# Will this change to a Trainium2 kernel pass its check?

The kernel runs 3 model parts in a row (f5, fnetb, gmlpl) on the 8 cores of one Trainium2 chip. It is written with Tile and Bass and kept as a source tree under src/, which a build step joins into one file. The check builds it, runs it in the instruction-level simulator with the race detector on, and compares the outputs with a reference. The source before the change passes.

## The change

~~~diff
--- a/src/f5/config.py
+++ b/src/f5/config.py
@@ -5,6 +5,6 @@
 EPS = 1e-6
 SCALE = 0.125
 PER_CORE = D // CORES
-WARM_MOD, WARM_ROPE, WARM_MIX, WARM_NORM, WARM_END = 60, 14, 30, 16, 12
+WARM_MOD, WARM_ROPE, WARM_MIX, WARM_NORM, WARM_END = 80, 14, 30, 16, 12
 WARM_TOP = 3
 
--- a/src/f5/front.py
+++ b/src/f5/front.py
@@ -13,25 +13,24 @@
     norms.append(first.tile(1))
     first.scale(0, norms[0])
     spread = rope.spread(nc, s, b)
+    norms.append(first.tile(2))
     first.scale(1, norms[1])
-    norms.append(first.tile(2))
-    first.scale(2, norms[2])
-    norms.append(first.tile(3))
-    first.scale(3, norms[3])
     free = rope.turn(nc, arena, s, b, consts, spread)
     cols.turn(nc, s, arena.bank16(2, cols.n), consts)
+    outs = [arena.bank(bank, 6, at=384) for bank in (0, 1)]
+    s.wait(nc.tensor, silu)
+    halves = [modulate.product(nc, s, b, outs[0], 0)]
+    norms.append(first.tile(3))
+    for a in (2, 3, 4):
+        first.scale(a, norms[a])
+        norms += [first.tile(a + 2)] if a < 4 else []
     first.turn(0, {2: cols.ready, 6: free[0], 7: free[1]})
     for a in (1, 2, 3):
         first.turn(a)
-    outs = [arena.bank(bank, 6, at=384) for bank in (6, 7)]
-    s.wait(nc.tensor, silu)
-    halves = [modulate.product(nc, s, b, outs[0], 0)]
-    norms += [first.tile(4), first.tile(5)]
-    first.scale(4, norms[4])
     halves.append(modulate.product(nc, s, b, outs[1], 1))
     own = modulate.own(nc, s, b, outs, halves, early.col("b_mod", 0, 6))
     first.scale(5, norms[5])
-    first.turn(4, {6: own, 7: own})
+    first.turn(4, {0: own})
     first.turn(5)
     consts.fill_rest(nc, s)
     s.keep(*b.w_mod.all(), b.silu[:, :], b.silu16[:, :], *b.x.all(), b.stats[:, :, :, :], b.mv[:, :, :], b.rstd[:, :, :], b.nbias[:, :, :],
--- a/src/f5/modulate.py
+++ b/src/f5/modulate.py
@@ -14,9 +14,8 @@
             last = nc.tensor.matmul(out[:, j : j + 1], b.w_mod[k][:, j * 128 : (j + 1) * 128], b.silu16[:, k : k + 1], start=k == first, stop=k == first + KD // 2 - 1)
     return s.up("pe", last)
 def own(nc, s, b, outs, marks, bias):
-    s.wait(nc.vector, marks[0])
+    s.wait(nc.vector, marks[1])
     s.wait(nc.vector, s.up("dve", nc.vector.tensor_tensor(b.mod_own[:, :], outs[0], bias, ALU.add)))
-    s.wait(nc.vector, marks[1])
     return s.up("dve", nc.vector.tensor_tensor(b.mod_own[:, :], outs[1], b.mod_own[:, :], ALU.add), b.mod_own[:, :])
 def flat(b):
     return b.mod[:, :, :].rearrange("p r c -> p (r c)")
~~~

## Review

The diff moves the modulation product's outputs from banks 6 and 7 to banks 0 and 1 at offset 384 in src/f5/front.py, and changes the waits in own. What does the whole of front.py do around the hunk, and what are first, cols, free and arena there?

~~~text
$ cat -n src/f5/front.py | sed -n '1,60p'
1	from concourse import mybir
2	from src.f5 import modulate, rope
3	from src.f5.config import KT
4	from src.f5.ln1 import FirstNorm
5	ALU = mybir.AluOpType
6	def run(nc, arena, s, b, consts, early, cols):
7	    consts.fill(nc, s)
8	    early.turn(nc, s, arena.bank16(0, early.n), consts, consts.ready)
9	    s.wait(nc.gpsimd, consts.filled)
10	    first = FirstNorm(nc, arena, s, b, consts)
11	    norms = [first.tile(0)]
12	    silu = modulate.silu_cond(nc, s, b, early)
13	    norms.append(first.tile(1))
14	    first.scale(0, norms[0])
15	    spread = rope.spread(nc, s, b)
16	    first.scale(1, norms[1])
17	    norms.append(first.tile(2))
18	    first.scale(2, norms[2])
19	    norms.append(first.tile(3))
20	    first.scale(3, norms[3])
21	    free = rope.turn(nc, arena, s, b, consts, spread)
22	    cols.turn(nc, s, arena.bank16(2, cols.n), consts)
23	    first.turn(0, {2: cols.ready, 6: free[0], 7: free[1]})
24	    for a in (1, 2, 3):
25	        first.turn(a)
26	    outs = [arena.bank(bank, 6, at=384) for bank in (6, 7)]
27	    s.wait(nc.tensor, silu)
28	    halves = [modulate.product(nc, s, b, outs[0], 0)]
29	    norms += [first.tile(4), first.tile(5)]
30	    first.scale(4, norms[4])
31	    halves.append(modulate.product(nc, s, b, outs[1], 1))
32	    own = modulate.own(nc, s, b, outs, halves, early.col("b_mod", 0, 6))
33	    first.scale(5, norms[5])
34	    first.turn(4, {6: own, 7: own})
35	    first.turn(5)
36	    consts.fill_rest(nc, s)
37	    s.keep(*b.w_mod.all(), b.silu[:, :], b.silu16[:, :], *b.x.all(), b.stats[:, :, :, :], b.mv[:, :, :], b.rstd[:, :, :], b.nbias[:, :, :],
38	           b.cs[:, :, :, :], b.cos2[:, :, :], b.sin2[:, :, :], by="pe act dve pool")
39	    s.keep(*arena.banks(*range(8)), by="pe act dve")
~~~

Lines 8, 22 and 26 of src/f5/front.py show early.turn on bank 0, cols.turn on bank 2 and the products' outputs; FirstNorm comes from src/f5/ln1.py by line 4. Which banks do tile, scale and turn in FirstNorm touch, and what do their waits and the dictionary argument order?

~~~text
$ cat -n src/f5/ln1.py | sed -n '1,70p'
1	from src.common.norm import Norm
2	from src.f5.config import EPS, KD, KT
3	BY_DVE = (5,)
4	class FirstNorm:
5	    def __init__(self, nc, arena, s, b, consts):
6	        self.nc, self.arena, self.s, self.b, self.consts = nc, arena, s, b, consts
7	        self.ready = [None] * KT
8	    def tile(self, a):
9	        nc, s, b = self.nc, self.s, self.b
10	        norm = Norm(nc, s, EPS, b.stats[:, a, :, :], b.mv[:, a, :], b.rstd[:, a, :], self.consts.minus_half[:, :])
11	        for j in range(2):
12	            norm.part(j, b.x[a][:, j * 512 : (j + 1) * 512])
13	        norm.finish()
14	        return norm
15	    def scale(self, a, norm):
16	        b = self.b
17	        if a in BY_DVE:
18	            self.ready[a] = norm.by_dve(b.x[a], b.x[a])
19	        else:
20	            norm.bias(b.nbias[:, a, :])
21	            self.ready[a] = norm.by_act(b.x[a], b.x[a], b.nbias[:, a, :])
22	    def turn(self, a, free={}):
23	        nc, s, b = self.nc, self.s, self.b
24	        s.wait(nc.tensor, self.ready[a])
25	        for k in range(KD):
26	            s.wait(nc.tensor, free.get(k))
27	            out = self.arena.bank16(k, 128, at=a * 128)
28	            last = nc.tensor.transpose(out, b.x[a][:, k * 128 : (k + 1) * 128], self.consts.eye)
29	        return s.up("pe", last)
~~~

Line 26 of src/f5/front.py calls arena.bank with an offset of 384, and the diff changes src/f5/modulate.py around own. What do product, silu_cond and own in modulate.py read, write and wait on before and after the hunk?

~~~text
$ cat -n src/f5/modulate.py | sed -n '1,60p'
1	from concourse import mybir
2	from src.f5.config import KD
3	ALU, ACTF = mybir.AluOpType, mybir.ActivationFunctionType
4	def silu_cond(nc, s, b, cols):
5	    cond = cols.col("cond", 0, KD)
6	    s.wait(nc.scalar, cols.ready)
7	    s.wait(nc.vector, s.up("act", nc.scalar.activation(b.silu[:, :], cond, ACTF.Tanh, scale=0.5)))
8	    s.wait(nc.vector, s.up("dve", nc.vector.tensor_scalar(b.silu[:, :], b.silu[:, :], 1.0, 0.5, ALU.add, ALU.mult)))
9	    return s.up("dve", nc.vector.tensor_tensor(b.silu16[:, :], b.silu[:, :], cond, ALU.mult))
10	def product(nc, s, b, out, half):
11	    first = half * KD // 2
12	    for j in range(6):
13	        for k in range(first, first + KD // 2):
14	            last = nc.tensor.matmul(out[:, j : j + 1], b.w_mod[k][:, j * 128 : (j + 1) * 128], b.silu16[:, k : k + 1], start=k == first, stop=k == first + KD // 2 - 1)
15	    return s.up("pe", last)
16	def own(nc, s, b, outs, marks, bias):
17	    s.wait(nc.vector, marks[0])
18	    s.wait(nc.vector, s.up("dve", nc.vector.tensor_tensor(b.mod_own[:, :], outs[0], bias, ALU.add)))
19	    s.wait(nc.vector, marks[1])
20	    return s.up("dve", nc.vector.tensor_tensor(b.mod_own[:, :], outs[1], b.mod_own[:, :], ALU.add), b.mod_own[:, :])
21	def flat(b):
22	    return b.mod[:, :, :].rearrange("p r c -> p (r c)")
23	def one_plus(nc, s, b):
24	    pair = b.mod[:, :, :].rearrange("p r c -> p (r c)").rearrange("p (m k) -> p m k", k=KD)
25	    for m in (1, 4):
26	        last = s.up("dve", nc.vector.tensor_scalar_add(pair[:, m, :], pair[:, m, :], 1.0))
27	    return last
28	def turn_gates(nc, s, b, consts, out):
29	    s.wait(nc.vector, s.up("pe", nc.tensor.transpose(out, flat(b), consts.eye32)))
30	    return s.up("dve", nc.vector.tensor_copy(b.modT[:, :], out), b.modT[:, :])
31	def gates(nc, b, scratch):
32	    nc.sync.dma_start(out=scratch[:, :], in_=b.modT[:, :])
33	    for i, m in enumerate((2, 5)):
34	        row = scratch[8 * m : 8 * m + 8, :].rearrange("k p -> (k p)")
35	        nc.sync.dma_start(out=b.gates[:, i, :], in_=row.partition_broadcast(b.gates.shape[0]))
~~~

Lines 8, 22 and 26 of src/f5/front.py name arena.bank16, arena.bank and early.turn. Where in src/ are bank, bank16, turn, up, wait and keep defined?

~~~text
$ grep -rnE 'def (bank|bank16|banks|turn|up|wait|keep|spread|tile|scale|fill|warm)\b|WARM_|class ' src
src/gmlpl/norm.py:3:from src.gmlpl.config import EPS, ROWS, WARM_HEADS
src/gmlpl/norm.py:14:    pulse.end(norm.by_dve(g.xn[:, :], x), WARM_HEADS)
src/gmlpl/config.py:6:WARM_HEADS, WARM_STATS, WARM_PARTS = 16, 14, 16
src/gmlpl/gate.py:3:from src.gmlpl.config import EPS, KF, KT, T, WARM_STATS
src/gmlpl/gate.py:47:    warm(nc, arena, consts, 4, WARM_STATS)
src/gmlpl/plan.py:3:class Buffers:
src/schedule.py:10:from src.f5.config import BLOCK, D, WARM_END, WARM_MIX, WARM_MOD
src/schedule.py:14:from src.fnetb.config import WARM_END as FN_WARM_END
src/schedule.py:15:from src.fnetb.config import WARM_SHARE, WARM_SPREAD, WARM_STEP
src/schedule.py:21:from src.gmlpl.config import MINE, WARM_PARTS
src/schedule.py:83:            keep_warm(nc, arena, sections, consts, 7, WARM_MOD, cols=128, at=384)
src/schedule.py:102:        keep_warm(nc, arena, sections, consts, 4, WARM_MIX)
src/schedule.py:111:            keep_warm(nc, arena, sections, consts, 6, WARM_END)
src/schedule.py:125:                keep_warm(nc, arena, sections, consts, 2, FN_WARM_END)
src/schedule.py:131:                        pulse = Pulse(nc, arena, s, consts, 0, WARM_STEP)
src/schedule.py:132:                        pulse.end(norm2.second_norm(nc, s, f, consts, 0, f.nx16[:, :], stream, pulse), WARM_SHARE)
src/schedule.py:138:                keep_warm(nc, arena, sections, consts, 6, WARM_SPREAD)
src/schedule.py:144:                pulse = Pulse(nc, arena, s, consts, 0, WARM_STEP)
src/schedule.py:159:            keep_warm(nc, arena, sections, consts, 0, WARM_PARTS)
src/common/norm.py:3:class Norm:
src/common/warm.py:1:def warm(nc, arena, consts, bank, n, cols=400, at=0):
src/common/warm.py:12:class Pulse:
src/common/section.py:3:class Section:
src/common/section.py:6:    def up(self, line, ins, *final):
src/common/section.py:14:    def wait(self, engine, *marks):
src/common/section.py:18:    def keep(self, *tensors, by):
src/common/section.py:27:class Sections:
src/common/arena.py:9:class Region:
src/common/arena.py:17:class Arena:
src/common/arena.py:26:    def bank(self, b, cols=BANK, rows=128, at=0):
src/common/arena.py:29:    def bank16(self, b, cols=2 * BANK, rows=128, at=0):
src/common/arena.py:32:    def banks(self, *numbers):
src/common/stream.py:2:class Stream:
src/common/consts.py:18:class Consts:
src/common/consts.py:39:    def fill(self, nc, s):
src/common/columns.py:2:class Columns:
src/common/columns.py:13:    def turn(self, nc, s, out, consts, wait=None):
src/common/pieces.py:3:class Rows:
src/common/pieces.py:15:class Cols:
src/fnetb/config.py:6:WARM_NORM, WARM_END, WARM_STEP, WARM_SHARE, WARM_SPREAD = 15, 12, 5, 4, 10
(66 lines in all)
~~~

FirstNorm.turn writes bank k at 16-bit column a*128 for each k, and product writes six columns at 384. The first product moves ahead of turn(0), and b.w_mod is read in it. What do lines 28 to 106 of src/schedule.py, where keep_warm uses bank 7 at 384 and WARM_MOD, run around the front, and who loads w_mod?

~~~text
$ cat -n src/schedule.py | sed -n '28,106p'
28	    cs = [(b.cs[:, i, 2 * a : 2 * a + 2, :], chunks(ins["f5_" + n][256 * (2 - a) : 256 * (3 - a), :])) for i, n in enumerate(("cos", "sin")) for a in range(3)]
29	    names = [("b_q", "f5_b_q"), ("b_k", "f5_b_k"), ("b_v", "f5_b_v")] + [(f"{v}_a{i}", f"fnetb_{v}_a{i}") for i in (0, 1) for v in "gb"] + [("g_g", "gmlpl_g_a0"), ("g_b", "gmlpl_b_a0")]
30	    names += [("b_up", "f5_b_up"), ("b_up0", "fnetb_b_m0up"), ("b_up1", "fnetb_b_m1up")]
31	    stream.load([*consts.early(nc), x[0], x[1]])
32	    stream.together([early.load("cond", ins["f5_cond"][0, :]), early.load("b_mod", ins["f5_b_mod"])], nc.scalar)
33	    stream.together(cs)
34	    stream.together([cols.load(name, ins[src]) for name, src in names], nc.scalar)
35	    w_mod = b.w_mod.loads(ins["f5_w_mod"])
36	    stream.load([w_mod[0], x[2], w_mod[1]])
37	    stream.load([(dst[:, :, :], chunks(ins["f5_w_" + n])) for n, dst in (("q", b.wq), ("k", b.wk), ("v", b.wv))])
38	    stream.load(consts.late(nc))
39	def own_rows(b, ins, me):
40	    return [(b.x_own[BLOCK * i : BLOCK * (i + 1), :], ins["f5_x"][bass.ds(me * BLOCK + 256 * (2 - i), BLOCK), :]) for i in range(3)]
41	def blocks_of(out, rows, n):
42	    return [(out[256 * (n - 1 - k) : 256 * (n - k), :].rearrange("(c i) d -> i c d", i=BLOCK), rows[BLOCK * k : BLOCK * (k + 1), :, :]) for k in range(n)]
43	def y0_stores(out, b, x):
44	    late = out[256:, 0:768].rearrange("(b c u p) d -> b u c p d", b=2, c=8, u=2)
45	    shared = [(late[1 - j // 2, j % 2], x[:, j, :]) for j in range(4)]
46	    return shared + [(out[0:256, 0:768].rearrange("(c i) d -> i c d", i=BLOCK), b.y0[:, :, :])] + blocks_of(out[:, 768:], b.y0_rest, 3)
47	def gmlp_loads(stream, g, own, ins, me):
48	    w = ins["gmlpl_w_in0"]
49	    for row in (g.bv, g.bpos, g.bout):
50	        stream.tc.nc.gpsimd.memset(row[:, :], 0.0)
51	    wp = ins["gmlpl_w_pos0"].rearrange("(c u q) t -> u c q t", c=8, u=2)
52	    bp = ins["gmlpl_b_pos0"].rearrange("(c u q) o -> o u c q", c=8, u=2)
53	    stream.together([(g.wp_rows[:, u, :], wp[u]) for u in range(2)])
54	    stream.load([(g.w_v[:, :, :], chunks(w[:, bass.ds(me * MINE + 3072, MINE)])), (g.w_u[:, :, :], chunks(w[:, bass.ds(me * MINE, MINE)]))])
55	    stream.load([(g.bv[0:1, :], ins["gmlpl_b_in0"][bass.ds(me * MINE + 3072, MINE)].unsqueeze(0))])
56	    stream.load([own.load("b_u", ins["gmlpl_b_in0"][bass.ds(me * MINE, MINE)])])
57	    stream.load([(dst[:, :], ins["gmlpl_" + n].partition_broadcast(128)) for n, dst in (("g_s0", g.gs), ("b_s0", g.bs))])
58	    stream.together([(g.bpos[0:1, u * 128 : (u + 1) * 128], bp[:, u]) for u in range(2)])
59	    stream.load([(g.w_out[:, :, :], chunks(ins["gmlpl_w_out0"])), (g.bout[0:1, :], ins["gmlpl_b_out0"].unsqueeze(0))])
60	def run(tc, ins, outs):
61	    nc = tc.nc
62	    ins = {k: v[(slice(None),) * len(v.shape)] for k, v in ins.items()}
63	    outs = [v[:, :] for v in outs]
64	    arena = Arena(nc, 206 * K)
65	    const = Region(*ZONES["const"])
66	    consts = Consts(arena, const)
67	    early = Columns(arena, const, "early", [("cond", 8), ("b_mod", 6)])
68	    parts = [("b_q", 1), ("b_k", 1), ("b_v", 1)] + [(f"{v}_a{i}", 6) for i in (0, 1) for v in "gb"]
69	    cols = Columns(arena, const, "vectors", parts + [("g_g", 8), ("g_b", 8), ("b_up", 16), ("b_up0", 12), ("b_up1", 12)])
70	    own = Columns(arena, const, "own", [("b_u", 3)])
71	    b = Buffers(arena, ZONES)
72	    f = FnetBuffers(arena, ZONES)
73	    g = GmlpBuffers(arena, ZONES, 36 * K)
74	    sections, stream = Sections(tc), Stream(tc)
75	    scratch = nc.dram_tensor("gate_rows", [48, 128], F32)
76	    weights = [loads.weights(f, ins, i) for i in range(2)]
77	    with tc.manual_schedule(engines=set(ORDERED)):
78	        first_loads(nc, stream, b, early, cols, consts, ins)
79	        with open_to(tc, b.mod[:, :, :]) as cc:
80	            with sections.open("front", "pe act dve pool") as s:
81	                front.run(nc, arena, s, b, consts, early, cols)
82	            gather_columns(cc, b.mod, b.mod_own)
83	            keep_warm(nc, arena, sections, consts, 7, WARM_MOD, cols=128, at=384)
84	        with open_to(tc, b.mixR[:, :, :]) as cc:
85	            stream.hold()
86	            stream.load(b.w_o.loads(ins["f5_w_o"]) + b.w_up.loads(ins["f5_w_up"]) + b.w_down.loads(ins["f5_w_down"]))
87	            with sections.open("project", "pe act dve pool") as s:
88	                project.run(nc, arena, s, b, cols, consts, stream)
89	            nc.gpsimd.memset(b.rows[:, :], 0.0)
90	            stream.together([(b.rows[0:1, n * D : (n + 1) * D], ins[w].unsqueeze(0)) for n, w in enumerate(("f5_b_o", "f5_b_down"))])
91	            modulate.gates(nc, b, scratch)
92	            me = nc.sync.partition_id()
93	            stream.together(own_rows(b, ins, me))
94	            with sections.open("attention", "pe act dve pool") as s:
95	                attention.attend(nc, arena, b, consts, cols, s, project.late)
96	            stream.together(loads.token_tables(f, ins, me, 2 * (me // 2) + (me + 1) % 2))
97	            stream.hold()
98	            stream.load(weights[0])
99	            scatter_columns(cc, b.mixR, b.mixT)
100	        with sections.open("permute", "pool") as s:
101	            tables.permute(nc, s, f)
102	        keep_warm(nc, arena, sections, consts, 4, WARM_MIX)
103	        with open_to(tc, f.x0[:, :, :], f.xp[64:, :], sems=2) as cc:
104	            with sections.open("tail", "pe act dve pool") as s:
105	                tail.run(nc, arena, s, b, consts, cols, stream)
106	            nc.gpsimd.memset(f.rows[:, :], 0.0)
~~~

Lines 26 and 29 of src/common/arena.py define bank and bank16, which place the moved outputs and the transposes. What bytes does the offset select in each, and what unit is BANK?

~~~text
$ cat -n src/common/arena.py | sed -n '1,40p'
1	from concourse import mybir
2	F32, BF16 = mybir.dt.float32, mybir.dt.bfloat16
3	BANK = 512
4	def nbytes(shape, dtype):
5	    n = 4 if dtype == F32 else 2
6	    for s in shape[1:]:
7	        n *= s
8	    return (n + 31) // 32 * 32
9	class Region:
10	    def __init__(self, at, size):
11	        self.at, self.end, self.next = at, at + size, at
12	    def take(self, shape, dtype):
13	        at = self.next
14	        self.next += nbytes(shape, dtype)
15	        assert self.next <= self.end, f"region overflows by {self.next - self.end} bytes"
16	        return at
17	class Arena:
18	    def __init__(self, nc, size):
19	        self.nc = nc
20	        block = nc.alloc_sbuf_tensor("arena", [128, size], mybir.dt.uint8)
21	        self.base, self.size = nc.lookup_mloc(block).addr, size
22	        self.psum = [nc.alloc_psum_tensor(f"banks{i}", [128, 2 * BANK], F32) for i in range(4)]
23	    def place(self, name, at, shape, dtype=BF16):
24	        assert 0 <= at and at + nbytes(shape, dtype) <= self.size, (name, at)
25	        return self.nc.alloc_sbuf_tensor_at(name, list(shape), dtype, offset=self.base + at)
26	    def bank(self, b, cols=BANK, rows=128, at=0):
27	        at += (b % 2) * BANK
28	        return self.psum[b // 2][:rows, at : at + cols]
29	    def bank16(self, b, cols=2 * BANK, rows=128, at=0):
30	        at += (b % 2) * 2 * BANK
31	        return self.psum[b // 2][:, :].bitcast(BF16)[:rows, at : at + cols]
32	    def banks(self, *numbers):
33	        return [self.psum[i][:, :] for i in sorted({b // 2 for b in numbers})]
~~~

Lines 15 and 21 of src/f5/front.py call rope.spread and rope.turn, and free[0] and free[1] guard banks 6 and 7 in turn(0). Which banks, engines and waits do spread and turn use, and does either touch bank 0 or 1?

~~~text
$ cat -n src/f5/rope.py | sed -n '1,60p'
1	from concourse import mybir
2	from src.f5.config import BLOCK, BLOCKS, E, KT, T
3	ALU, ACTF = mybir.AluOpType, mybir.ActivationFunctionType
4	HALF = T // 2
5	def by_position(x):
6	    return x.rearrange("p (c b i) -> p c b i", b=BLOCKS, i=BLOCK)
7	def by_row(x):
8	    return x.rearrange("p (b c i) -> p c b i", b=BLOCKS, i=BLOCK)
9	def spread(nc, s, b):
10	    marks = []
11	    for t, two in enumerate((b.cos2, b.sin2)):
12	        src = b.cs[:, t, :, :].unsqueeze(3).unsqueeze(2).broadcast_to([128, KT, 2, 32, 2])
13	        marks.append(s.up("pool", nc.gpsimd.tensor_copy(two[:, :, :].rearrange("p a (h i u) -> p a h i u", h=2, u=2), src)))
14	    return marks
15	def turn(nc, arena, s, b, consts, marks):
16	    free = []
17	    for t, (two, dst) in enumerate(((b.cos2, b.cosT), (b.sin2, b.sinT))):
18	        out = arena.bank16(6 + t, T)
19	        s.wait(nc.tensor, marks[t])
20	        for a in range(KT):
21	            last = nc.tensor.transpose(out[:, a * 128 : (a + 1) * 128], two[:, a, :], consts.eye)
22	        s.wait(nc.scalar, s.up("pe", last))
23	        free.append(s.up("act", nc.scalar.copy(by_position(dst[:, :]), by_row(out)), dst[:, :]))
24	    return free
~~~

Line 6 of src/common/section.py defines up and line 14 defines wait, and the change drops one wait on marks[0] in own. How are semaphores counted and waited for, and what does keep do?

~~~text
$ cat -n src/common/section.py | sed -n '1,60p'
1	from contextlib import contextmanager
2	LINES = ("pe", "act", "dve", "pool", "dma")
3	class Section:
4	    def __init__(self, sems):
5	        self.sems, self.count, self.done, self.kept = sems, dict.fromkeys(sems, 0), {}, []
6	    def up(self, line, ins, *final):
7	        step = 16 if line == "dma" else 1
8	        self.count[line] += step
9	        ins.then_inc(self.sems[line], step)
10	        mark = (self.sems[line], self.count[line])
11	        if final:
12	            self.done.setdefault(mark, []).extend(final)
13	        return mark
14	    def wait(self, engine, *marks):
15	        for mark in marks:
16	            if mark is not None:
17	                engine.wait_ge(*mark)
18	    def keep(self, *tensors, by):
19	        self.kept.append((tensors, by))
20	    def close(self):
21	        for line, n in self.count.items():
22	            if n:
23	                self.done.setdefault((self.sems[line], n), [])
24	        for tensors, by in self.kept:
25	            for line in by.split():
26	                self.done[(self.sems[line], self.count[line])].extend(tensors)
27	class Sections:
28	    def __init__(self, tc):
29	        self.tc, self.turn = tc, dict.fromkeys(LINES, 0)
30	        self.sems = {line: [tc.alloc_semaphore(f"{line}_{i}") for i in range(2)] for line in LINES}
31	    @contextmanager
32	    def open(self, name, lines):
33	        sems = {}
34	        for line in lines.split():
35	            sems[line] = self.sems[line][self.turn[line] % 2]
36	            self.turn[line] += 1
37	        s = Section(sems)
38	        with self.tc.tile_critical(name=name, done=s.done):
39	            yield s
40	            s.close()
~~~

Line 23 of src/f5/rope.py shows the Activation copy that frees banks 6 and 7. Bytes of product and transposes in bank 0 are apart. Open hazards: early's reads of bank 0 against the earlier product, the reordered norms, the accumulate flags in a shared bank. From early.turn in front.py: which engine reads bank 0 in turn of src/common/columns.py, and what is ready?

~~~text
$ cat -n src/common/columns.py | sed -n '1,40p'
1	from src.common.arena import BF16, F32
2	class Columns:
3	    def __init__(self, arena, region, name, parts):
4	        self.first, n = {}, 0
5	        for part, rows in parts:
6	            self.first[part], n = n, n + rows
7	        self.n = n
8	        self.rows = arena.place(name + "_rows", region.take([128, 128], BF16), [n, 128], BF16)
9	        self.cols = arena.place(name + "_cols", region.take([128, n], F32), [128, n], F32)
10	    def load(self, name, vector):
11	        first, n = self.first[name], vector.shape[0] // 128
12	        return (self.rows[first : first + n, :], vector.rearrange("(k p) -> k p", p=128))
13	    def turn(self, nc, s, out, consts, wait=None):
14	        s.wait(nc.tensor, wait)
15	        s.wait(nc.vector, s.up("pe", nc.tensor.transpose(out, self.rows[:, :], consts.eye[0 : self.n, 0 : self.n])))
16	        self.ready = s.up("dve", nc.vector.tensor_copy(self.cols[:, :], out))
17	        s.keep(self.rows[:, :], self.cols[:, :], by=" ".join(line for line in s.sems if line in ("pe", "dve", "act")))
18	    def col(self, name, k=0, n=1):
19	        at = self.first[name] + k
20	        return self.cols[:, at : at + n]
~~~

Lines 10 to 21 of src/f5/ln1.py build Norm and call part, finish, bias, by_act and by_dve, whose order the change alters by moving tile(2) ahead of scale(1). Which engines, waits and scratch do these methods in src/common/norm.py use, and does any depend on the call order?

~~~text
$ cat -n src/common/norm.py | sed -n '1,60p'
1	from concourse import mybir
2	ALU, ACTF = mybir.AluOpType, mybir.ActivationFunctionType
3	class Norm:
4	    def __init__(self, nc, s, eps, parts, mv, rstd, minus_half):
5	        self.nc, self.s, self.eps = nc, s, eps
6	        self.parts, self.mv, self.rstd, self.minus_half = parts, mv, rstd, minus_half
7	    def part(self, j, x):
8	        self.last = self.s.up("dve", self.nc.vector.bn_stats(out=self.parts[:, j, :], in_=x))
9	    def finish(self):
10	        nc, s, mv = self.nc, self.s, self.mv
11	        s.wait(nc.vector, self.last)
12	        s.wait(nc.vector, s.up("dve", nc.vector.bn_aggr(out=mv[:, 0:2], in_=self.parts)))
13	        s.wait(nc.gpsimd, s.up("dve", nc.vector.tensor_scalar_add(mv[:, 1:2], mv[:, 1:2], self.eps)))
14	        self.ready = s.up("pool", nc.gpsimd.tensor_tensor(self.rstd, mv[:, 1:2], self.minus_half, ALU.pow))
15	    def by_dve(self, out, x, mark=True):
16	        self.s.wait(self.nc.vector, self.ready)
17	        ins = self.nc.vector.tensor_scalar(out, x, self.mv[:, 0:1], self.rstd, ALU.subtract, ALU.mult)
18	        return self.s.up("dve", ins)
19	    def bias(self, out):
20	        self.s.wait(self.nc.vector, self.ready)
21	        self.biased = self.s.up("dve", self.nc.vector.tensor_scalar(out, self.mv[:, 0:1], -1.0, self.rstd, ALU.mult, ALU.mult))
22	    def by_act(self, out, x, bias):
23	        self.s.wait(self.nc.scalar, self.biased)
24	        return self.s.up("act", self.nc.scalar.activation(out, x, ACTF.Identity, bias=bias, scale=self.rstd))
~~~

Line 14 of src/f5/modulate.py sets start and stop per column, and now transposes write bank 0 between the product and the read in own. What do the pages in docs say of start, of zeroing and of other data in the same PSUM bank?

~~~text
$ grep -rnE 'start=|start flag|zero region|pending|same bank|accumulation group' docs
(library or docs, not printed)
~~~

Lines 13 and 14 of docs/trainium-docs/memories/02-psum.md say that start=True clears has_written bits and no data, in the bank of its output and for the quadrants written; the norm methods use per-tile scratch and only earlier marks. Still open is WARM_MOD at 80, from the config hunk. How do keep_warm and warm use the count, and which section's semaphores do they raise?

~~~text
$ grep -rnE 'def keep_warm|  warm\(|range\(n\)|def warm|sections\.open\(|matmul\(.*consts|bank\(bank, cols|w_mod|keep\(out|up\("pe", last' src
src/gmlpl/total.py:8:            nc.tensor.matmul(out, consts.ones[:, 0:16], g.bout[:, at], start=True, stop=False)
src/gmlpl/total.py:14:            mark = s.up("pe", nc.tensor.matmul(out, consts.stack, g.recv[u][:, at], start=False, stop=True))
src/gmlpl/project.py:11:        turned = s.up("pe", last)
src/gmlpl/project.py:29:        s.wait(nc.scalar, s.up("pe", nc.tensor.matmul(out, consts.ones[:, :], g.bv[:, :], start=False, stop=True)))
src/gmlpl/project.py:42:        s.wait(nc.scalar, s.up("pe", last))
src/gmlpl/gate.py:8:        nc.tensor.matmul(out, consts.ones[:, :], g.bpos[:, :], start=True, stop=False)
src/gmlpl/gate.py:29:                s.wait(nc.vector, s.up("pe", last))
src/gmlpl/gate.py:42:            s.wait(engine, s.up("pe", last))
src/gmlpl/gate.py:47:    warm(nc, arena, consts, 4, WARM_STATS)
src/main.py:5:    spec = {"f5_w_mod": cols, "f5_b_mod": (EVERY,)}
src/schedule.py:35:    w_mod = b.w_mod.loads(ins["f5_w_mod"])
src/schedule.py:36:    stream.load([w_mod[0], x[2], w_mod[1]])
src/schedule.py:42:    return [(out[256 * (n - 1 - k) : 256 * (n - k), :].rearrange("(c i) d -> i c d", i=BLOCK), rows[BLOCK * k : BLOCK * (k + 1), :, :]) for k in range(n)]
src/schedule.py:80:            with sections.open("front", "pe act dve pool") as s:
src/schedule.py:87:            with sections.open("project", "pe act dve pool") as s:
src/schedule.py:94:            with sections.open("attention", "pe act dve pool") as s:
src/schedule.py:100:        with sections.open("permute", "pool") as s:
src/schedule.py:104:            with sections.open("tail", "pe act dve pool") as s:
src/schedule.py:108:            with sections.open("vectors0", "pe act") as s:
src/schedule.py:123:                with sections.open(f"fnet{i}", "pe act dve pool") as s:
src/schedule.py:130:                    with sections.open("between", "pe dve pool") as s:
src/schedule.py:134:                with sections.open("residual", "pool") as s:
src/schedule.py:136:                with sections.open("vectors1", "pe act") as s:
src/schedule.py:143:            with sections.open("own", "pe dve pool") as s:
src/schedule.py:148:        with sections.open("wpos", "pe dve pool") as s:
src/schedule.py:151:            with sections.open("project", "pe act dve") as s:
src/schedule.py:157:            with sections.open("gate", "pe act dve pool") as s:
src/schedule.py:163:            with sections.open("total", "pe act dve") as s:
src/common/warm.py:1:def warm(nc, arena, consts, bank, n, cols=400, at=0):
src/common/warm.py:2:    out = arena.bank(bank, cols, at=at)
src/common/warm.py:3:    for _ in range(n):
src/common/warm.py:4:        last = nc.tensor.matmul(out, consts.eye, consts.all[:, 0:cols], start=True, stop=True)
src/common/warm.py:6:def keep_warm(nc, arena, sections, consts, bank, n, **where):
src/common/warm.py:9:    with sections.open("warm", "pe") as s:
src/common/pieces.py:7:        self.parts = [arena.place(f"{name}_{i}", region.take(shape, dtype), shape, dtype) for i in range(n)]
src/common/pieces.py:19:        self.parts = [arena.place(f"{name}_{i}", region.take(shape, dtype), shape, dtype) for i in range(n)]
src/fnetb/norm1.py:16:        turned = s.up("pe", last)
src/fnetb/mix.py:10:        done = s.up("pe", last)
src/fnetb/mix.py:29:        s.wait(nc.vector, s.up("pe", last))
src/fnetb/layer.py:10:    warm(nc, arena, consts, 2, WARM_NORM)
(62 lines in all)
~~~

The last grep gave warm.py lines 2 to 4, where the count sets the number of closed matmuls into one bank, and line 9, which opens a PE section; lines 5, 7 and 8 were not printed. The reads of bank 0, the norms and the dropped wait are ordered on lines read. Does the check on the changed kernel agree?

## Verdict

1. The change puts the products in banks 0 and 1, runs the first before turn(0), moves norm calls, some of them behind rope.turn and the first product, and of the two product marks has own wait for marks[1] alone.
2. Bytes: arena.py 26-31 puts the product at 384*4 = 1536 of its bank; turn(5) ends at (5*128+128)*2 = 1536. They do not overlap. Bank 0's early columns: 8+6 = 14 BF16 values, read by DVE (columns.py 15-16) before silu's mark, for which PE waits.
3. Between product 0 and own, transposes write bank 0. Line 13 of the PSUM page says that start=True clears bits and no data in its zero region; modulate.py 14 closes each group before the next, so the sums stay.
4. Dropped wait: both marks are on the pe semaphore and section.py 6-13 counts up, so marks[1] covers marks[0]. It also keeps DVE off bank 0 while turn(0..3) writes it.
5. turn(4) waits for own at k=0, its first transpose; PE order (ln1.py 25-28) covers bank 1. Banks 6 and 7 keep free[0] and free[1] in turn(0), bank 2 keeps cols.ready.
6. Reordered norms use slices per a; norms[2..5] exist before use. Section waits read name marks issued earlier, so no cycle appears; DMA loads at schedule.py 31-36 show no compute wait.
7. WARM_MOD adds closed matmuls in bank 7 after the front; warm.py 5, 7 and 8 were unread, a small open risk.
The heaviest risk, step 3, likely comes out clean.

Forecast: passes.

## The check

~~~text
tile_stack_f5_fnetb_gmlpl.py: 40 modules, 1370 lines
Relative error of output 0 in the simulator: 2.490e-03
Relative error of output 1 in the simulator: 4.566e-03
Relative error of output 2 in the simulator: 6.131e-03
1 passed
~~~

## What the pass rests on

The check passed, as the answer said, and bank 0, which holds the first product, is now also written by transposes between that product and own. Line 11 of docs/trainium-docs/memories/02-psum.md speaks of two engines at once on one bank and quadrant. Does the simulator or its race detector in lib/concourse look at PSUM by bank or by bytes?

~~~text
$ grep -rnE 'PSUM_COLLISION|[Pp]sum.{0,40}(collision|race)|(collision|race).{0,40}[Pp]sum|RaceCondition|bank.{0,30}(collision|conflict|race)' lib/concourse
(library or docs, not printed)
~~~

Line 11 of docs/trainium-docs/memories/02-psum.md names a collision when two of TensorE (writing), ScalarE and VectorE (reading or writing) use one bank and quadrant at once. Which lines of that page say whether the race detector or simulator reports such a collision?

~~~text
$ grep -rnE '[Cc]ollision|COLLISION|race detector' docs/trainium-docs/memories/02-psum.md
(library or docs, not printed)
~~~

Line 206 of docs/trainium-docs/memories/02-psum.md says the simulator's race detector refuses accesses of two engines to one bank and quadrant with no order between them, even at different bytes, and lib/concourse/race_detector.pyi line 44 names PsumBankConflict. So the wait on marks[1] ahead of the read of bank 0 decides more than bytes suggest. Does the check fail when that read waits only for marks[0], with marks[1] waited for after it?

In own, the wait on marks[1] before the first add holds DVE's read of bank 0 until turn(0) to turn(3), ahead of the second product on PE, have written bank 0. With marks[0] there, and marks[1] moved behind the add, that read follows product 0 but nothing orders it with those transposes. Bytes stay disjoint, 1536 to 1560 against 0 to 1024, and the second add keeps its wait. The race detector should report a bank conflict between PE and DVE.

~~~diff
--- a/src/f5/modulate.py
+++ b/src/f5/modulate.py
@@ -14,8 +14,9 @@
             last = nc.tensor.matmul(out[:, j : j + 1], b.w_mod[k][:, j * 128 : (j + 1) * 128], b.silu16[:, k : k + 1], start=k == first, stop=k == first + KD // 2 - 1)
     return s.up("pe", last)
 def own(nc, s, b, outs, marks, bias):
+    s.wait(nc.vector, marks[0])
+    s.wait(nc.vector, s.up("dve", nc.vector.tensor_tensor(b.mod_own[:, :], outs[0], bias, ALU.add)))
     s.wait(nc.vector, marks[1])
-    s.wait(nc.vector, s.up("dve", nc.vector.tensor_tensor(b.mod_own[:, :], outs[0], bias, ALU.add)))
     return s.up("dve", nc.vector.tensor_tensor(b.mod_own[:, :], outs[1], b.mod_own[:, :], ALU.add), b.mod_own[:, :])
 def flat(b):
     return b.mod[:, :, :].rearrange("p r c -> p (r c)")
~~~

The build should pass and the run should stop with PsumBankConflict on bank 0, between the DVE add in own and a PE transpose of FirstNorm.turn (src/f5/ln1.py line 28), likely one of turn(0) to turn(3).

~~~text
tile_stack_f5_fnetb_gmlpl.py: 40 modules, 1371 lines
E   concourse.bass_interp.WorkerRaceCondition: Worker process crashed during simulation: 1 (exit code 1), 2 (exit code 1), 3 (exit code 1), 4 (exit code 1), 5 (exit code 1), 6 (exit code 1), 7 (exit code 1), 8 (exit code 1)
E   Worker 1 raised bass_rust.PsumBankConflict: PSUM bank conflict (core 0): DVE READ(banks0) and the earlier PE WRITE(banks0) both use PSUM bank 0, partitions 0-31, and nothing orders them: the earlier instruction is PE instruction #63 and engine DVE is only synchronized with PE instructions through #38. Two engines may not access one 2048-byte PSUM bank within the same 32-partition quadrant at the same time, reads included and whether or not their bytes overlap (here partitions 0-127 on PE and 0-127 on DVE): the bank is one single-ported RAM per partition and the hardware does not arbitrate. On trn2 the NEFF runs to completion and NRT reports TRAINIUM_NC_ERROR_TYPE_PSUM_COLLISION (NRT_EXEC_COMPLETED_WITH_ERR, code 1004), a colliding read can return corrupted data and a colliding Activation or DVE write is mostly dropped; measured for every pairing of a PE write, an Activation read or write and a DVE read or write in one block, clean across quadrants and across banks. Order the two with a semaphore wait, or put them on different banks. (neuron-cc's scheduler fences such pairs, in a 
E   Prior Instruction I-490 :  PE Matmult wait:S[act_0]>=7 out=[dt.bfloat16@banks0_set+384:[[2048, 128], [1, 128]]] in=[dt.bfloat16@timed_kernel/tables_96_set:[[400, 128], [1, 128]], dt.bfloat16@timed_kernel/f5_x_1_122_set+1024:[[2048, 128], [1, 128]]] start_tensor_calc=True stop_tensor_calc=True is_transpose=True tile_size=(128, 128) tile_position=(0, 0)  layer=timed_kernel
E   Current Instruction I-523 : DVE TensorTensor wait:S[pe_0]>=5 out=[dt.float32@timed_kernel/f5_mod_own_157_set:[[6, 128], [1, 6]]] in=[dt.float32@banks0_set+384:[[1024, 128], [1, 6]], dt.float32@timed_kernel/early_cols_102_set+8:[[14, 128], [1, 6]]] op=AluOpType.add  update:S[dve_0]++1 layer=timed_kernel
E   Prior WRITE AP: PhysicalAccessPattern(ap=[[2048, 128], [1, 128]], offset=384, dtype=dt.bfloat16, dynamic_ap_info=None, memref='banks0', memsetref='banks0_set', shape_register=None, bass_ap=None)
E   Current READ AP: PhysicalAccessPattern(ap=[[1024, 128], [1, 6]], offset=384, dtype=dt.float32, dynamic_ap_info=None, memref='banks0', memsetref='banks0_set', shape_register=None, bass_ap=None)
E   Prior Instruction Traceback:
E     File "test_sim_stack_f5_fnetb_gmlpl.py", line 1161, in test_tile_stack_f5_fnetb_gmlpl
E       _rtest()
E     File "test_sim_stack_f5_fnetb_gmlpl.py", line 867, in test_tile_stack_f5_fnetb_gmlpl
E       _ret = tile_stack_f5_fnetb_gmlpl_kernel(tc, ins, outs)
E     File "src/main.py:15, in tile_stack_f5_fnetb_gmlpl_kernel
E       schedule__run(tc, ins, outs)
E     File "src/schedule.py:81, in schedule__run
E       f5_front__run(nc, arena, s, b, consts, early, cols)
E     File "src/f5/front.py:29, in f5_front__run
E       first.turn(a)
E     File "src/f5/ln1.py:28, in turn
E       last = nc.tensor.transpose(out, b.x[a][:, k * 128 : (k + 1) * 128], self.consts.eye)
E   Current Instruction Traceback:
E     File "test_sim_stack_f5_fnetb_gmlpl.py", line 1161, in test_tile_stack_f5_fnetb_gmlpl
E       _rtest()
E     File "test_sim_stack_f5_fnetb_gmlpl.py", line 867, in test_tile_stack_f5_fnetb_gmlpl
E       _ret = tile_stack_f5_fnetb_gmlpl_kernel(tc, ins, outs)
E     File "src/main.py:15, in tile_stack_f5_fnetb_gmlpl_kernel
E       schedule__run(tc, ins, outs)
E     File "src/schedule.py:81, in schedule__run
E       f5_front__run(nc, arena, s, b, consts, early, cols)
E     File "src/f5/front.py:31, in f5_front__run
E       own = f5_modulate__own(nc, s, b, outs, halves, early.col("b_mod", 0, 6))
E     File "src/f5/modulate.py:18, in f5_modulate__own
E       s.wait(nc.vector, s.up("dve", nc.vector.tensor_tensor(b.mod_own[:, :], outs[0], bias, f5_modulate__ALU.add)))
E   (The other workers' errors are in this exception's `raised`, and on stderr.)
1 failed
~~~

## Why

In the changed src/f5/front.py the first product writes bank 0 before turn(0) to turn(3) transpose into that bank. In src/f5/modulate.py, own waits for marks[1] before its first add; the second product follows those transposes on PE, so its mark on the pe semaphore covers them. With marks[0] there and marks[1] waited for after the add, the run stopped with PsumBankConflict: the DVE add's read of bank 0 was unordered against a transpose from src/f5/ln1.py line 28, although their bytes are disjoint. The runs do not isolate the wait {0: own} in turn(4) or the reordered norms. In both passing versions own's first add was ordered after the PE writes issued to its bank before it; in the failing one, after the product it reads but not after later transposes into that bank.

Read before the verdict: src/f5/front.py:1-60, src/f5/ln1.py:1-70, src/f5/modulate.py:1-60, src/schedule.py:28-106, src/common/arena.py:1-40, src/f5/rope.py:1-60, src/common/section.py:1-60, src/common/columns.py:1-40, src/common/norm.py:1-60.
